# Will this change to a Trainium2 kernel pass its check?

The kernel runs 3 model parts in a row (vith, stable3, phimoe) on the 8 cores of one Trainium2 chip. It is written with Tile and Bass and kept as a source tree under src/, which a build step joins into one file. The check builds it, runs it in the instruction-level simulator with the race detector on, and compares the outputs with a reference. The source before the change passes.

## The change

~~~diff
--- a/src/common/norm.py
+++ b/src/common/norm.py
@@ -19,7 +19,8 @@
 def shift_of(env, mean, rstd):
     rows, n = rstd.shape
     shift = env.small.tile([rows, n], F32, name=f"bn_shift{n}")
-    env.nc.vector.scalar_tensor_tensor(shift[:], mean, -1.0, rstd, op0=OP.mult, op1=OP.mult)
+    env.nc.gpsimd.tensor_tensor(shift[:], mean, rstd, op=OP.mult)
+    env.nc.gpsimd.tensor_scalar_mul(shift[:], shift[:], -1.0)
     return shift[:]
 def normalize(env, out, x, mean, rstd):
     env.nc.vector.tensor_scalar(out, x, mean, rstd, OP.subtract, OP.mult)
--- a/src/phimoe/expert.py
+++ b/src/phimoe/expert.py
@@ -10,7 +10,7 @@
             last = mm.group(env, ps[:, n, :], [(turn.features(env.h_all[:, i, :], c.KT, first + n), sel[:, i, :]) for i in range(2)])
         for n in range(4):
             k = first + n
-            norm.gain_bias(env, "act" if n % 2 else "dve", hT[:, k, :], ps[:, n, :], env.consts.column("phimoe_g_m", k), env.consts.column("phimoe_b_m", k))
+            norm.gain_bias(env, "act" if first % 8 else "dve", hT[:, k, :], ps[:, n, :], env.consts.column("phimoe_g_m", k), env.consts.column("phimoe_b_m", k))
     return hT, last
 def hidden(env, e, hT, bank, copy=0):
     nc, w = env.nc, env.w_in[e][:].rearrange("p k (j m) -> p k m j", m=c.FT)
--- a/src/schedule.py
+++ b/src/schedule.py
@@ -61,7 +61,7 @@
     oproj.piece(env, c.R, 1)
     oproj.piece(env, c.R, 2)
     h2 = ln2.normalize(env, c.R)
-    warm.pe(env, 20, 7)
+    warm.pe(env, 20, 0)
     up.run(env, c.Z, [lambda: ln2.turned(env, c.R, h2), lambda: ln2.keep(env, c.R)], fold.weight_steps(env),
            lambda last: env.stream.start(moe_load.up(env, 0), after=last))
     lm_hand.open_exchanges(env)
@@ -74,7 +74,7 @@
     for m in range(3):
         sums.finish(m)
     warm.pe(env, 8, 3)
-    lm_hand.run(env, env.y0[c.Z][0:c.Z.own, :], 6)
+    lm_hand.run(env, env.y0[c.Z][0:c.Z.own, :], (6, 7))
     down.run(env, c.R)
     warm.pe(env, 8, 6)
 def stable3(env):
--- a/src/stable3/attn.py
+++ b/src/stable3/attn.py
@@ -57,8 +57,9 @@
         pt = env.bank(bank, [128, 3, 128], BF16, "mixT3")
         for n, (at, width) in enumerate(c.MIX):
             turn.block(env, pt[0:width, n, :], self.rows[:, at:at + width])
-        mm.copy(env, "act", env.mixT3[:, 0:2, self.here], pt[:, 0:2, :])
-        mm.copy(env, "dve", env.mixT3[0:64, 2, self.here], pt[0:64, 2, :])
+        engine = "dve" if self.i % 2 else "act"
+        mm.copy(env, engine, env.mixT3[:, 0:2, self.here], pt[:, 0:2, :])
+        mm.copy(env, engine, env.mixT3[0:64, 2, self.here], pt[0:64, 2, :])
 def units(env, half):
     return [Unit(env, half, pair) for pair in range(c.HEADS // PAIR)]
 
--- a/src/stable3/hand.py
+++ b/src/stable3/hand.py
@@ -8,16 +8,15 @@
     env.zT_all = [env.place("stable3.zT_all", x) for x in range(2)]
     for x in range(2):
         env.moves["zT", x] = Exchange(env, env.zT_all[x])
-def run(env, z, bank):
+def run(env, z, banks):
     mean, rstd = norm.stats_of(env, [[z[:, at:at + width] for at, width in cuts()]], c.EPS)
     zn = env.place("stable3.zn")
     norm.normalize(env, zn[:], z, mean, rstd)
-    pt = env.bank(bank, [128, c.KT, c.OWN], BF16, "zT")
     for x in range(2):
-        zT = env.place("stable3.zT", x)
-        for k in range(N * x, N * x + N):
-            turn.block(env, pt[:, k, :], turn.features(zn, c.KT, k))
-        mm.copy(env, "act" if x else "dve", zT[:], pt[:, N * x:N * x + N, :])
+        zT, pt = env.place("stable3.zT", x), env.bank(banks[x], [128, N, c.OWN], BF16, "zT")
+        for k in range(N):
+            turn.block(env, pt[:, k, :], turn.features(zn, c.KT, N * x + k))
+        mm.copy(env, "act" if x else "dve", zT[:], pt[:])
         env.moves["zT", x].gather(zT, "R p k j -> S p R k j")
 def begin_spread(env):
     env.h3T = [env.place("stable3.hT", i) for i in range(c.TILES)]
--- a/src/vith/attn.py
+++ b/src/vith/attn.py
@@ -48,12 +48,12 @@
         attend.divide(env, rows[:].rearrange("p (h e) -> p h e", h=c.HEADS), ps[:], c.HEADS, c.HD)
     def turn(self, n):
         env, rows = self.env, self.rows[n]
-        pt = env.bank((attend.SCORES[1], attend.SCORES[1] + 1)[n % 2], [128, 2, 128], BF16, "mixT")
-        turn.block(env, pt[:, 0, :], rows[:, 0:128])
-        turn.block(env, pt[0:32, 1, :], rows[:, 128:160])
+        pA, pB = (env.bank(attend.SCORES[1] + x, [128, 128], BF16, "mixT") for x in range(2))
+        turn.block(env, pA[:], rows[:, 0:128])
+        turn.block(env, pB[0:32, :], rows[:, 128:160])
         own = slice(16 * n, 16 * n + 16)
-        mm.copy(env, "act", self.sendA[:, :, own], pt[:, 0, :].rearrange("p (s b) -> p s b", b=16))
-        mm.copy(env, "dve", self.sendB[:, :, own], pt[0:32, 1, :].rearrange("p (s b) -> p s b", b=16))
+        mm.copy(env, "act", self.sendA[:, :, own], pA[:].rearrange("p (s b) -> p s b", b=16))
+        mm.copy(env, "dve", self.sendB[:, :, own], pB[0:32, :].rearrange("p (s b) -> p s b", b=16))
     def send(self):
         self.env.moves[self.g, "mix"].send(("rearrange", self.sendA, "R p S j -> S p R j", {}),
                                            ("rearrange", self.sendB, "R (x b) S j -> S (R b) x j", {"b": 16}))
--- a/src/vith/front.py
+++ b/src/vith/front.py
@@ -1,7 +1,7 @@
 from src.common import mm, norm, turn
 from src.common.env import BF16
 from src.vith import config as c
-TURN, QKV, HEADS = (0, 1, 2), (3, 4), (5, 6)
+TURN, QKV, HEADS = (0, 1, 2, 7), (3, 4), (5, 6)
 class Rows:
     def __init__(self, env, i):
         self.env, self.i = env, i
@@ -16,14 +16,14 @@
             norm.normalize(env, self.xn[:], x[:], self.mean, self.rstd)
 def turn_pair(env, pair):
     cols = slice(pair[0].i * 128, (pair[1].i + 1) * 128)
-    for first in range(0, c.KT, 4):
-        ks = range(first, min(first + 4, c.KT))
-        ps = env.bank(TURN[first // 4], [128, len(ks), 256], BF16, "hT")
+    for first in range(0, c.KT, 8):
+        ks = range(first, min(first + 8, c.KT))
+        ps = [env.bank(TURN[first // 4 + odd], [128, len(ks) // 2, 256], BF16, "hT") for odd in range(2)]
         for n, k in enumerate(ks):
             for x, rows in enumerate(pair):
-                turn.block(env, ps[:, n, x * 128:(x + 1) * 128], turn.features(rows.xn, c.KT, k))
+                turn.block(env, ps[n % 2][:, n // 2, x * 128:(x + 1) * 128], turn.features(rows.xn, c.KT, k))
         for n, k in enumerate(ks):
-            norm.gain_bias(env, "act" if k % 2 else "dve", env.hT[:, k, cols], ps[:, n, :],
+            norm.gain_bias(env, "act" if n % 2 else "dve", env.hT[:, k, cols], ps[n % 2][:, n // 2, :],
                            env.consts.column("vith_g_a", k), env.consts.column("vith_b_a", k))
 def products(env, i):
     nc, ps = env.nc, env.bank(QKV[i % 2], [128, c.QKV], name="qkv")
@@ -31,14 +31,15 @@
     for k in range(c.KT):
         nc.tensor.matmul(ps[:], env.hT[:, k, i * 128:(i + 1) * 128], env.w_qkv[:, :, k, :], start=False, stop=k == c.KT - 1)
     qk = env.place("vith.qk", i % 3)
-    mm.copy(env, "act", qk[:], ps[:, 0:320])
-    mm.copy(env, "dve", env.v[:, i, :, 0:c.HD], ps[:, 320:480].rearrange("p (h e) -> p h e", h=2))
+    engine = "dve" if i % 2 else "act"
+    mm.copy(env, engine, qk[:], ps[:, 0:320])
+    mm.copy(env, engine, env.v[:, i, :, 0:c.HD], ps[:, 320:480].rearrange("p (h e) -> p h e", h=2))
     return qk
 def heads(env, i, qk):
     pt = env.bank(HEADS[i % 2], [c.HD, 4, 128], BF16, "qkT")
     for n in range(4):
         turn.block(env, pt[:, n, :], qk[:, n * c.HD:(n + 1) * c.HD])
-    mm.copy(env, "dve" if i % 2 else "act", env.qkT[0:c.HD, :, i * 128:(i + 1) * 128], pt[:])
+    mm.copy(env, "act" if i % 2 else "dve", env.qkT[0:c.HD, :, i * 128:(i + 1) * 128], pt[:])
 def begin(env):
     env.hT, env.v = env.place("vith.hT"), env.place("vith.v")
     env.rows = r = [Rows(env, i) for i in range(c.TILES)]
--- a/src/vith/ln2.py
+++ b/src/vith/ln2.py
@@ -3,12 +3,15 @@
 from src.common.exchange import Exchange
 from src.vith import config as c
 def normalize(env, g):
-    x1 = env.x1[g][:].rearrange("p n d -> p (n d)")[:, 0:c.DIM]
-    mean, rstd = norm.stats_of(env, [[x1[:, at:at + width] for at, width in c.cuts()]], c.EPS)
-    h2, half = env.place(g.buf("h2")), c.DIM // 2
+    mean, rstd = norm.stats_of(env, [[x[:] for x in env.x1[g]]], c.EPS)
+    h2 = env.place(g.buf("h2"))
     shift = norm.shift_of(env, mean, rstd)
-    norm.apply(env, "act", h2[:, 0:half], x1[:, 0:half], rstd, shift)
-    norm.normalize(env, h2[:, half:], x1[:, half:], mean, rstd)
+    for n, (at, width) in enumerate(c.cuts()):
+        out, x = h2[:, at:at + width], env.x1[g][n][:]
+        if n == 0:
+            norm.apply(env, "act", out, x, rstd, shift)
+        else:
+            norm.normalize(env, out, x, mean, rstd)
     return h2
 def open_exchanges(env, g):
     env.h2T_all[g] = [env.place(g.buf("h2T_all"), x) for x in range(2)]
@@ -16,21 +19,23 @@
         env.moves[g, "h2T", x] = Exchange(env, env.h2T_all[g][x])
 def turned(env, g, h2):
     n = c.KT // 2
-    pt = env.bank(6 if g is c.Z else 7, [128, c.KT, g.own], BF16, "h2T")
-    for k in range(c.KT):
-        turn.block(env, pt[:, k, :], turn.features(h2, c.KT, k))
     for x in range(2):
         h2T = env.place(g.buf("h2T"), x)
+        ps = [env.bank(bank, [128, n, g.own], BF16, "h2T") for bank in (6 if g is c.Z else 2, 7)]
         for k in range(n):
-            norm.gain_bias(env, "act" if k % 2 else "dve", h2T[:, k, :], pt[:, n * x + k, :],
+            turn.block(env, ps[k % 2][:, k, :], turn.features(h2, c.KT, n * x + k))
+        for k in range(n):
+            norm.gain_bias(env, "act" if k % 2 else "dve", h2T[:, k, :], ps[k % 2][:, k, :],
                            env.consts.column("vith_g_m", n * x + k), env.consts.column("vith_b_m", n * x + k))
         env.moves[g, "h2T", x].gather(h2T, "R p k j -> S p R k j")
 def keep(env, g):
-    x1 = env.x1[g][:].rearrange("p n d -> p (n d)")[:, 0:c.DIM]
     hi, lo = env.x1_parts[g]
-    mm.copy(env, "act", hi[0:g.own, :], x1)
-    env.nc.vector.tensor_sub(lo[0:g.own, :], x1, hi[0:g.own, :])
-    env.nc.vector.tensor_add(lo[0:g.own, :], lo[0:g.own, :], env.b_down[0:g.own, :])
+    for n, (at, width) in enumerate(c.cuts()):
+        cols = (slice(0, g.own), slice(at, at + width))
+        mm.copy(env, "act", hi[cols], env.x1[g][n][:])
+        env.nc.vector.tensor_sub(lo[cols], env.x1[g][n][:], hi[cols])
+    own = slice(0, g.own)
+    env.nc.vector.tensor_add(lo[own, :], lo[own, :], env.b_down[own, :])
 def clear(env, g):
     env.x1_parts[g] = env.place(g.buf("x1_hi")), env.place(g.buf("x1_lo"))
     for part in env.x1_parts[g]:
--- a/src/vith/oproj.py
+++ b/src/vith/oproj.py
@@ -1,9 +1,9 @@
 from src.vith import config as c
 def begin(env, g):
-    env.x1[g] = env.bank(0 if g is c.Z else 3, [g.own, 3, 512], name="x1")
+    env.x1[g] = [env.bank((0 if g is c.Z else 3) + n, [g.own, width], name="x1") for n, (_, width) in enumerate(c.cuts())]
 def piece(env, g, n):
     nc, (gotA, gotB), (at, width) = env.nc, env.got_mix[g], c.cuts()[n]
-    out, cols = env.x1[g][:, n, 0:width], slice(at, at + width)
+    out, cols = env.x1[g][n][:], slice(at, at + width)
     nc.tensor.matmul(out, env.consts.ones[0:1, 0:g.own], env.b_o[:, cols], start=True, stop=False)
     nc.tensor.matmul(out, env.consts.ident[0:g.own, 0:g.own], env.x_own[g][:, cols], start=False, stop=False)
     for r in range(8):
--- a/src/vith/up.py
+++ b/src/vith/up.py
@@ -2,7 +2,7 @@
 from src.common import mm
 from src.vith import config as c
 ACT = mybir.ActivationFunctionType
-BANKS = {c.Z: (6, 0, 1, 2, 3), c.R: (6, 3, 6, 3, 6)}
+BANKS = {c.Z: (6, 0, 1, 3, 4), c.R: (6, 3, 6, 3, 6)}
 class Up:
     def __init__(self, env, g):
         self.env, self.g = env, g
~~~

## Review

The diff moves PSUM banks in front.py, ln2.py, attn.py, hand.py and up.py. Which lines of src/ take a bank through env.bank or warm the tensor engine through warm.pe, and with which bank numbers?

~~~text
$ grep -rnE '\.bank\(|def bank|warm\.pe|BANKS|SCORES|TURN\b|HEADS =|QKV\b.*=' src
src/stable3/reduce.py:14:            ps = env.bank(banks[(3 * side + n) % len(banks)], [32, width], name="y1")
src/stable3/hand.py:15:    pt = env.bank(bank, [128, c.KT, c.OWN], BF16, "zT")
src/stable3/attn.py:17:        ps = env.bank(attend.SCORES[n], [128, PAIR, 512], name="s_tr3")
src/stable3/attn.py:24:        ps = self.env.bank(bank, [128, PAIR, 256], name="max_row3")
src/stable3/attn.py:35:        ps = env.bank(attend.WEIGHTS[j % 2], [128, PAIR, 256], name="s_rt3")
src/stable3/attn.py:50:        ps = env.bank(bank, [128, c.HEADS, c.HD + 1], name="mix3")
src/stable3/attn.py:57:        pt = env.bank(bank, [128, 3, 128], BF16, "mixT3")
src/stable3/fold.py:22:            self.ps = env.bank(self.banks[n], [128, c.WIDTH], F32, "bias3")
src/stable3/qkv.py:12:            ps[n] = env.bank(self.banks[n], [128, c.WIDTH], name="qkv3")
src/stable3/qkv.py:24:        pt = env.bank(bank, [c.HD, 2 * c.HEADS, 128], BF16, "qkT3")
src/stable3/oproj.py:15:            ps = env.bank(banks[(2 * n + i) % len(banks)], [128, width], name="o3")
src/schedule.py:37:    warm.pe(env, 22, 7)
src/schedule.py:64:    warm.pe(env, 20, 7)
src/schedule.py:76:    warm.pe(env, 8, 3)
src/schedule.py:79:    warm.pe(env, 8, 6)
src/schedule.py:92:    warm.pe(env, 10, 2)
src/schedule.py:101:    warm.pe(env, 20, 0)
src/common/warm.py:8:    ps = env.bank(bank, [P, 512], name="warm")
src/common/arena.py:60:    def bank(self, first, shape, dtype, name="ps"):
src/common/env.py:22:    def bank(self, first, shape, dtype=F32, name="ps"):
src/common/env.py:23:        return self.arena.bank(first, shape, dtype, name)
src/common/attend.py:8:SCORES, WEIGHTS, ROWS, MIX = (0, 2), (4, 5), 6, 7
src/vith/down.py:4:BANKS = (4, 5, 7)
src/vith/down.py:13:            ps = env.bank(BANKS[(g.tiles * m + n) % 3], [128, width], name="down")
src/vith/reduce.py:11:        ps, cols = env.bank(self.banks[m], [g.own, width], name="y0"), slice(at, at + width)
src/vith/config.py:5:QKV = 3 * HEADS * HD
src/vith/ln2.py:19:    pt = env.bank(6 if g is c.Z else 7, [128, c.KT, g.own], BF16, "h2T")
src/vith/front.py:4:TURN, QKV, HEADS = (0, 1, 2), (3, 4), (5, 6)
src/vith/front.py:21:        ps = env.bank(TURN[first // 4], [128, len(ks), 256], BF16, "hT")
src/vith/front.py:29:    nc, ps = env.nc, env.bank(QKV[i % 2], [128, c.QKV], name="qkv")
src/vith/front.py:38:    pt = env.bank(HEADS[i % 2], [c.HD, 4, 128], BF16, "qkT")
src/vith/attn.py:20:        ps = env.bank(attend.SCORES[n % 2], [128, 2, 512], name="s_tr")
src/vith/attn.py:26:        ps = env.bank(attend.ROWS, [128, len(self.heads), g.tokens], name="max_row")
src/vith/attn.py:34:        ps = env.bank(attend.WEIGHTS[j % 2], [128, n, self.g.tokens], name="s_rt")
src/vith/attn.py:44:        ps = env.bank((attend.MIX, attend.SCORES[0])[n % 2], [128, c.HEADS, c.HD + 1], name="mix")
src/vith/attn.py:51:        pt = env.bank((attend.SCORES[1], attend.SCORES[1] + 1)[n % 2], [128, 2, 128], BF16, "mixT")
src/vith/up.py:5:BANKS = {c.Z: (6, 0, 1, 2, 3), c.R: (6, 3, 6, 3, 6)}
src/vith/up.py:14:            self.ps[f] = env.bank(BANKS[g][f], [128, 8, g.own], name="up")
src/vith/oproj.py:3:    env.x1[g] = env.bank(0 if g is c.Z else 3, [g.own, 3, 512], name="x1")
src/phimoe/expert.py:8:        ps = env.bank(banks[first // 4 % len(banks)], [128, 4, 2 * c.CHUNK], name="hT3")
(46 lines in all)
~~~

The grep listed the bank takers: schedule.py warms at 37, 64, 76, 79, 92 and 101, and arena.py:60 defines bank; the print stops short of the 46 lines. How does arena.py lay out a bank, and does it release an earlier holder?

~~~text
$ cat -n src/common/arena.py | sed -n '1,80p'
1	import random
2	from dataclasses import dataclass
3	from concourse import mybir
4	from src.common import clock
5	BANK = 2048
6	GRAIN = 64
7	@dataclass(frozen=True)
8	class Buf:
9	    name: str
10	    shape: tuple
11	    dtype: object
12	    first: str
13	    last: str
14	    copies: int = 1
15	    @property
16	    def bytes(self):
17	        n = mybir.dt.size(self.dtype)
18	        for d in self.shape[1:]:
19	            n *= d
20	        return -(-n // GRAIN) * GRAIN
21	    @property
22	    def life(self):
23	        return clock.at(self.first), clock.at(self.last)
24	def _fit(bufs):
25	    placed, offsets = [], {}
26	    for b in bufs:
27	        size, (lo, hi) = b.bytes * b.copies, b.life
28	        assert lo <= hi, f"{b.name}: lives backwards"
29	        at = 0
30	        for o, n in sorted((o, n) for o, n, (s, e) in placed if s <= hi and lo <= e):
31	            if at + size <= o:
32	                break
33	            at = max(at, o + n)
34	        placed.append((at, size, (lo, hi)))
35	        offsets[b.name] = at
36	    return offsets, max(o + n for o, n, _ in placed)
37	def solve(bufs, limit):
38	    rng = random.Random(1)
39	    by_size = sorted(bufs, key=lambda b: (-b.bytes * b.copies, b.name))
40	    best = _fit(by_size)
41	    for _ in range(400):
42	        if best[1] <= limit:
43	            break
44	        best = min(best, _fit(sorted(by_size, key=lambda b: -b.bytes * b.copies * rng.uniform(0.5, 2))), key=lambda f: f[1])
45	    assert best[1] <= limit, f"the buffers need {best[1]} bytes of {limit}"
46	    return best
47	class Arena:
48	    def __init__(self, sbuf, psum, bufs, limit):
49	        self.sbuf, self.psum = sbuf, psum
50	        self.bufs = {b.name: b for b in bufs}
51	        assert len(self.bufs) == len(bufs), "two buffers of one name"
52	        self.offsets, self.peak = solve(bufs, limit)
53	        self.count = 0
54	    def place(self, name, copy=0):
55	        b = self.bufs[name]
56	        assert 0 <= copy < b.copies
57	        self.count += 1
58	        label = f"{name.replace('.', '_')}_{self.count}"
59	        return self.sbuf.tile(list(b.shape), b.dtype, name=label, tag=label, offset=self.offsets[name] + copy * b.bytes)
60	    def bank(self, first, shape, dtype, name="ps"):
61	        self.count += 1
62	        label = f"{name}_{self.count}"
63	        return self.psum.tile(list(shape), dtype, name=label, tag=label, offset=first * BANK)
~~~

arena.py:60-63 makes each bank a fresh tile at first * 2048 bytes; these lines hold no release. From the schedule.py hunks: in which order do oproj, ln2, warm, up, fold and hand run?

~~~text
$ cat -n src/schedule.py | sed -n '24,103p'
24	        begin(env)
25	        vith(env)
26	        stable3(env)
27	        phimoe(env)
28	def begin(env):
29	    env.consts = k = Consts(env)
30	    warm.begin(env)
31	    env.stream.start([k.columns_load(0)] + load.first(env) + [k.columns_load(1)] + lm_load.qkv(env) + load.rest(env) + lm_load.rest(env)
32	                     + moe_load.gates(env))
33	    load.own_rows(env)
34	    env.qkT = env.place("vith.qkT")
35	    attend.pad(env, env.qkT, 2)
36	    k.make_columns(0)
37	    warm.pe(env, 22, 7)
38	    front.begin(env)
39	def constants(env):
40	    env.consts.rest()
41	    env.consts.make_columns(1)
42	    fold.columns(env)
43	    for g in c.GROUPS:
44	        attn.open_exchange(env, g)
45	    route.constants(env)
46	def vith(env):
47	    front.run(env, constants)
48	    for g in c.GROUPS:
49	        ln2.open_exchanges(env, g)
50	        ln2.clear(env, g)
51	    attn.run(env, fold.Bias(env, (attend.MIX, *attend.WEIGHTS)).steps())
52	    for g in c.GROUPS:
53	        oproj.begin(env, g)
54	    for n in range(3):
55	        oproj.piece(env, c.Z, n)
56	    h2 = ln2.normalize(env, c.Z)
57	    oproj.piece(env, c.R, 0)
58	    ln2.turned(env, c.Z, h2)
59	    down.open_exchanges(env, c.Z)
60	    ln2.keep(env, c.Z)
61	    oproj.piece(env, c.R, 1)
62	    oproj.piece(env, c.R, 2)
63	    h2 = ln2.normalize(env, c.R)
64	    warm.pe(env, 20, 7)
65	    up.run(env, c.Z, [lambda: ln2.turned(env, c.R, h2), lambda: ln2.keep(env, c.R)], fold.weight_steps(env),
66	           lambda last: env.stream.start(moe_load.up(env, 0), after=last))
67	    lm_hand.open_exchanges(env)
68	    down.open_exchanges(env, c.R)
69	    layer.begin(env)
70	    sums = reduce.Reduce(env, c.Z, (0, 1, 2))
71	    down.run(env, c.Z, [lambda m=m: sums.begin(m) for m in range(3)])
72	    up.run(env, c.R)
73	    moe.prepare(env)
74	    for m in range(3):
75	        sums.finish(m)
76	    warm.pe(env, 8, 3)
77	    lm_hand.run(env, env.y0[c.Z][0:c.Z.own, :], 6)
78	    down.run(env, c.R)
79	    warm.pe(env, 8, 6)
80	def stable3(env):
81	    moe.load_flag(env)
82	    for half in range(2):
83	        lm_oproj.open_exchanges(env, half)
84	    moe_hand.open_exchange(env)
85	    moe.open_exchanges(env)
86	    lm_reduce.begin(env)
87	    env.rank0.publish(env.outs[0], env.y0[c.Z][0:c.Z.own, :], 2, 4)
88	    last = layer.first_half(env, reduce.Reduce(env, c.R, (6, 7, 6)).all)
89	    env.stream.start(moe_load.up(env, 1), after=last)
90	    env.rank0.store()
91	    layer.second_half(env)
92	    warm.pe(env, 10, 2)
93	    lm_reduce.run(env, env.y0[c.Z], 0, (0, 1, 2, 3))
94	    layer.second_oproj(env, 0)
95	    moe_hand.run(env)
96	    layer.second_oproj(env, 1)
97	    env.rank0.publish(env.outs[0], env.y0[c.R][0:c.R.own, :], 0, 2)
98	    env.rank0.publish(env.outs[1], env.y1[0][0:32, :], 0, 2)
99	    env.rank0.store()
100	def phimoe(env):
101	    warm.pe(env, 20, 0)
102	    last = moe.first(env)
103	    env.stream.start(moe_load.down(env), after=last)
~~~

schedule.py:52-66 shows oproj.begin taking both groups' x1 first, and keep for c.R handed to up.run as a step at line 65, while up.py's BANKS for c.Z now reaches banks 3 and 4 of x1[c.R]. When does up.py allocate each bank relative to the steps?

~~~text
$ cat -n src/vith/up.py | sed -n '1,60p'
1	from concourse import mybir
2	from src.common import mm
3	from src.vith import config as c
4	ACT = mybir.ActivationFunctionType
5	BANKS = {c.Z: (6, 0, 1, 2, 3), c.R: (6, 3, 6, 3, 6)}
6	class Up:
7	    def __init__(self, env, g):
8	        self.env, self.g = env, g
9	        env.hidT[g] = env.place(g.buf("hidT"))
10	        self.ps = {}
11	    def half(self, f, x):
12	        env, g, n = self.env, self.g, c.KT // 2
13	        if x == 0:
14	            self.ps[f] = env.bank(BANKS[g][f], [128, 8, g.own], name="up")
15	        w = env.w_up[:].rearrange("p k (m f) -> p k f m", f=c.FT)
16	        for k in range(n):
17	            self.last = env.nc.tensor.matmul(self.ps[f][:], w[:, n * x + k, f, :], env.h2T_all[g][x][:, :, k, :], start=x == 0 and k == 0, stop=x == 1 and k == n - 1)
18	    def gelu(self, f):
19	        g = self.g
20	        out = self.env.hidT[g][:, f, :].rearrange("p (i s b) -> p s i b", i=g.tiles, s=8)
21	        self.env.nc.scalar.activation(out, self.ps[f][:].rearrange("p s (i b) -> p s i b", b=16), ACT.Gelu_apprx_tanh,
22	                                      bias=self.env.consts.column("vith_b_up", f))
23	def run(env, g, between=(), fillers=(), middle=None):
24	    up, fillers = Up(env, g), list(fillers)
25	    if g is c.R:
26	        for f in range(c.FT):
27	            up.half(f, 0)
28	            up.half(f, 1)
29	            up.gelu(f)
30	        return
31	    for x in range(2):
32	        for f in range(c.FT):
33	            up.half(f, x)
34	            if x == 0 and f < len(between):
35	                between[f]()
36	            if x == 1:
37	                up.gelu(f)
38	            if fillers:
39	                fillers.pop(0)()
40	        if x == 0 and middle:
41	            middle(up.last)
42	    for filler in fillers:
43	        filler()
~~~

up.py:31-39 allocates banks 6 and 0, runs turned and then keep after f 0 and 1, and takes 3 and 4 only at f 3 and 4, after that last x1[c.R] read printed. From the norm.py hunk: what do stats_of, shift_of, apply and gain_bias read?

~~~text
$ cat -n src/common/norm.py | sed -n '1,50p'
1	from concourse import mybir
2	from src.common.env import F32
3	OP = mybir.AluOpType
4	ACT = mybir.ActivationFunctionType
5	def pieces(x, width, step):
6	    return [x[:, c:c + step] for c in range(0, width, step)]
7	def stats_of(env, xs, eps):
8	    nc, rows, n = env.nc, xs[0][0].shape[0], len(xs)
9	    mv = env.small.tile([rows, n, 2], F32, name=f"bn_mv{n}")
10	    for i, parts in enumerate(xs):
11	        part = env.small.tile([rows, len(parts), 6], F32, name="bn_part")
12	        for m, x in enumerate(parts):
13	            nc.vector.bn_stats(part[:, m, :], x)
14	        nc.vector.bn_aggr(mv[:, i, :], part[:])
15	    rstd = env.small.tile([rows, n], F32, name=f"bn_rstd{n}")
16	    nc.vector.tensor_scalar_add(rstd[:], mv[:, :, 1], eps)
17	    nc.gpsimd.tensor_tensor(rstd[:], rstd[:], env.consts.neg_half[:rows, 0:1].to_broadcast([rows, n]), op=OP.pow)
18	    return mv[:, :, 0], rstd[:]
19	def shift_of(env, mean, rstd):
20	    rows, n = rstd.shape
21	    shift = env.small.tile([rows, n], F32, name=f"bn_shift{n}")
22	    env.nc.vector.scalar_tensor_tensor(shift[:], mean, -1.0, rstd, op0=OP.mult, op1=OP.mult)
23	    return shift[:]
24	def normalize(env, out, x, mean, rstd):
25	    env.nc.vector.tensor_scalar(out, x, mean, rstd, OP.subtract, OP.mult)
26	def apply(env, engine, out, x, scale, shift):
27	    if engine == "act":
28	        env.nc.scalar.activation(out, x, ACT.Identity, bias=shift, scale=scale)
29	    else:
30	        env.nc.vector.tensor_scalar(out, x, scale, shift, OP.mult, OP.add)
31	def gain_bias(env, engine, out, x, gain, bias):
32	    apply(env, engine, out, x, gain, bias)
~~~

norm.py:7-32 shows what the four functions read; the diff also turns env.x1[g] into a list and moves shift_of to gpsimd. Which lines of src/ use env.x1, shift_of or the gpsimd engine, and could any treat x1 as one tile?

~~~text
$ grep -rnE '\.x1\[|shift_of|gpsimd|lm_hand\.run|env\.x1\b' src
src/stable3/reduce.py:7:        env.nc.gpsimd.memset(y1[rows, :], 0.0)
src/stable3/layer.py:9:    env.nc.gpsimd.memset(env.v3[:, :, :, c.HD:c.HD + 1], 1.0)
src/stable3/layer.py:12:    env.nc.gpsimd.memset(env.mixT3[64:128, 2, :], 0.0)
src/stable3/layer.py:13:    env.nc.gpsimd.memset(env.w_o3[64:128, 2, :], 0.0)
src/stable3/fold.py:10:    env.nc.gpsimd.memset(b[:], 0.0)
src/stable3/fold.py:12:    env.nc.gpsimd.tensor_copy(b[:, :, 0], env.consts.columns[:, at:at + 2 * c.KT])
src/schedule.py:22:    env.x1, env.x1_parts, env.h2T_all, env.hidT, env.got, env.y0, env.got_mix, env.got3, env.w_in = {}, {}, {}, {}, {}, {}, {}, {}, {}
src/schedule.py:77:    lm_hand.run(env, env.y0[c.Z][0:c.Z.own, :], 6)
src/common/norm.py:17:    nc.gpsimd.tensor_tensor(rstd[:], rstd[:], env.consts.neg_half[:rows, 0:1].to_broadcast([rows, n]), op=OP.pow)
src/common/norm.py:19:def shift_of(env, mean, rstd):
src/common/warm.py:6:    env.nc.gpsimd.memset(env.zeros[:], 0.0)
src/common/consts.py:30:        nc.gpsimd.memset(self.ident[:], 0.0)
src/common/consts.py:33:        nc.gpsimd.memset(self.neg_half[:], -0.5)
src/common/consts.py:34:        nc.gpsimd.memset(self.ones[:], 1.0)
src/common/consts.py:39:        nc.gpsimd.tensor_scalar_mul(self.neg_ident[:], self.ident[:], -1.0)
src/common/consts.py:41:        nc.gpsimd.memset(self.sel[:], 0.0)
src/common/consts.py:46:        nc.gpsimd.memset(self.strips[:], 0.0)
src/common/consts.py:48:            nc.gpsimd.memset(self.strips[p:p + 1, :], 1.0)
src/common/consts.py:51:            self.env.nc.gpsimd.affine_select(out=ap, in_=ap, compare_op=OP.not_equal, fill=1.0, base=-first,
src/common/consts.py:54:        self.env.nc.gpsimd.memset(tile[:], 0.0)
src/common/consts.py:55:        self.env.nc.gpsimd.affine_select(out=tile[:], in_=tile[:], compare_op=OP.is_ge, fill=MASKED, base=0,
src/common/consts.py:76:        self.env.nc.gpsimd.tensor_copy(self.columns[:, cols], self.raw[part][:, cols])
src/common/attend.py:10:    env.nc.gpsimd.memset(qkT[64:128, :, :], 0.0)
src/common/attend.py:11:    env.nc.gpsimd.memset(qkT[ROW:ROW + 1, heads:2 * heads, :], 1.0)
src/vith/reduce.py:8:            env.nc.gpsimd.memset(y0[c.Z.own:, :], 0.0)
src/vith/ln2.py:6:    x1 = env.x1[g][:].rearrange("p n d -> p (n d)")[:, 0:c.DIM]
src/vith/ln2.py:9:    shift = norm.shift_of(env, mean, rstd)
src/vith/ln2.py:29:    x1 = env.x1[g][:].rearrange("p n d -> p (n d)")[:, 0:c.DIM]
src/vith/ln2.py:39:                env.nc.gpsimd.memset(part[row:row * 2, :], 0.0)
src/vith/front.py:14:            norm.apply(env, "act", self.xn[:], x[:], self.rstd, norm.shift_of(env, self.mean, self.rstd))
src/vith/oproj.py:3:    env.x1[g] = env.bank(0 if g is c.Z else 3, [g.own, 3, 512], name="x1")
src/vith/oproj.py:6:    out, cols = env.x1[g][:, n, 0:width], slice(at, at + width)
src/phimoe/route.py:11:    nc.gpsimd.memset(env.all_ones[:], 1.0)
src/phimoe/route.py:12:    nc.gpsimd.affine_select(out=env.upper[:], in_=env.all_ones[:], compare_op=OP.is_ge, fill=0.0, base=0, pattern=[[1, 128]], channel_multiplier=-1)
src/phimoe/route.py:13:    nc.gpsimd.iota(env.iota[:], pattern=[[1, c.CHUNK]], base=0, channel_multiplier=0, allow_small_or_imprecise_dtypes=True)
~~~

The grep printed env.x1 tile uses in ln2.py:6, 29 and oproj.py:3, 6, which the diff rewrites; norm.py:17 already runs gpsimd beside shift_of. From the attn.py hunk: which tiles hold banks 2 and 3 around turn, and do fillers hold 7, 4, 5 meanwhile?

~~~text
$ cat -n src/vith/attn.py | sed -n '8,87p'
8	    def __init__(self, env, g, heads):
9	        self.env, self.g, self.heads = env, g, heads
10	        self.q, self.k = env.qkT, env.qkT[:, c.HEADS:, :]
11	    def fronts(self):
12	        self.m = self.env.small.tile([128, len(self.heads), self.g.tiles], BF16, name="row_max")
13	        return [lambda x=x, n=n: self._front(x, n) for x in range(len(self.heads)) for n in range(self.g.tiles)]
14	    def backs(self):
15	        if self.heads[0] == 0:
16	            self.env.pT[self.g] = self.env.place(self.g.buf("pT"))
17	        return [lambda j=j: self._back(j) for j in range(c.TILES)]
18	    def _front(self, x, n):
19	        env, h, here = self.env, self.heads[x], slice((self.g.first + n) * 128, (self.g.first + n + 1) * 128)
20	        ps = env.bank(attend.SCORES[n % 2], [128, 2, 512], name="s_tr")
21	        for y in range(2):
22	            env.nc.tensor.matmul(ps[:, y, 0:384], self.q[:, h, here], self.k[:, h, y * 384:(y + 1) * 384], start=True, stop=True)
23	        attend.row_max(env, self.m[:, x, n:n + 1], ps[:, :, 0:384])
24	    def rows(self):
25	        env, g, first = self.env, self.g, self.heads[0]
26	        ps = env.bank(attend.ROWS, [128, len(self.heads), g.tokens], name="max_row")
27	        row = ps[attend.ROW:attend.ROW + 1, :, :]
28	        for x in range(len(self.heads)):
29	            for n in range(g.tiles):
30	                attend.max_to_row(env, row[:, x, n * 128:(n + 1) * 128], self.m[:, x, n:n + 1])
31	        mm.copy(env, "act", self.q[attend.ROW:attend.ROW + 1, first:first + len(self.heads), g.cols], row)
32	    def _back(self, j):
33	        env, first, n = self.env, self.heads[0], len(self.heads)
34	        ps = env.bank(attend.WEIGHTS[j % 2], [128, n, self.g.tokens], name="s_rt")
35	        for x, h in enumerate(self.heads):
36	            env.nc.tensor.matmul(ps[:, x, :], self.k[:, h, j * 128:(j + 1) * 128], self.q[:, h, self.g.cols], start=True, stop=True)
37	        attend.weights(env, env.pT[self.g][:, first:first + n, j, :], ps[:], c.SCALE)
38	class Mix:
39	    def __init__(self, env, g):
40	        self.env, self.g, self.rows = env, g, {}
41	        self.sendA, self.sendB = env.place(g.buf("mixA")), env.place(g.buf("mixB"))
42	    def values(self, n):
43	        env, pT = self.env, self.env.pT[self.g]
44	        ps = env.bank((attend.MIX, attend.SCORES[0])[n % 2], [128, c.HEADS, c.HD + 1], name="mix")
45	        for h in range(c.HEADS):
46	            mm.group(env, ps[:, h, :], [(pT[:, h, j, n * 128:(n + 1) * 128], env.v[:, j, h, :]) for j in range(c.TILES)])
47	        rows = self.rows[n] = env.place("vith.mix", n % 3)
48	        attend.divide(env, rows[:].rearrange("p (h e) -> p h e", h=c.HEADS), ps[:], c.HEADS, c.HD)
49	    def turn(self, n):
50	        env, rows = self.env, self.rows[n]
51	        pt = env.bank((attend.SCORES[1], attend.SCORES[1] + 1)[n % 2], [128, 2, 128], BF16, "mixT")
52	        turn.block(env, pt[:, 0, :], rows[:, 0:128])
53	        turn.block(env, pt[0:32, 1, :], rows[:, 128:160])
54	        own = slice(16 * n, 16 * n + 16)
55	        mm.copy(env, "act", self.sendA[:, :, own], pt[:, 0, :].rearrange("p (s b) -> p s b", b=16))
56	        mm.copy(env, "dve", self.sendB[:, :, own], pt[0:32, 1, :].rearrange("p (s b) -> p s b", b=16))
57	    def send(self):
58	        self.env.moves[self.g, "mix"].send(("rearrange", self.sendA, "R p S j -> S p R j", {}),
59	                                           ("rearrange", self.sendB, "R (x b) S j -> S (R b) x j", {"b": 16}))
60	def open_exchange(env, g):
61	    env.got_mix[g] = env.place(g.buf("gotA")), env.place(g.buf("gotB"))
62	    env.moves[g, "mix"] = Exchange(env, *env.got_mix[g])
63	def run(env, fillers):
64	    env.pT = {}
65	    z0, z1, r = Unit(env, c.Z, (0,)), Unit(env, c.Z, (1,)), Unit(env, c.R, (0, 1))
66	    attend.weave(z0.fronts(), fillers)
67	    front = z1.fronts()
68	    front[0]()
69	    z0.rows()
70	    attend.weave(front[1:], z0.backs())
71	    front = r.fronts()
72	    front[0]()
73	    z1.rows()
74	    attend.weave(front[1:], z1.backs())
75	    z, back = Mix(env, c.Z), r.backs()
76	    z.values(0)
77	    r.rows()
78	    z.values(1)
79	    for n in range(4):
80	        back[n]()
81	        z.turn(n)
82	        if n < 2:
83	            z.values(n + 2)
84	    z.send()
85	    back[4]()
86	    back[5]()
87	    mm.load_table(env, ACT.Gelu_apprx_tanh)
~~~

attn.py:49-56 and 75-86 show mixT filled and read within turn, after the last s_tr fronts; fillers ride only on line 66. Front.py's len(ks)//2 and ln2.py's widths depend on sizes: what are KT, DIM, FT, cuts, OWN and N?

~~~text
$ grep -rnE '^ *(DIM|KT|FT|HEADS|HD|TILES|OWN|P|N|CUTS|EPS|MIX)\b.*=|def cuts|return \[\(|range\(0, DIM|own\b.*=|self\.own|Group\(|tiles:|"vith\.(h2|x1|hid|Z|R)|x1_hi|x1_lo|"stable3\.z' src
src/stable3/config.py:2:TILES, KT = 4, HALF // 128
src/stable3/config.py:3:HEADS, HD, ROPE = 4, 80, 10
src/stable3/config.py:5:EPS, SCALE = 1e-6, 0.111803399
src/stable3/config.py:6:OWN = 64
src/stable3/config.py:7:MIX = ((0, 128), (128, 128), (256, 64))
src/stable3/hand.py:6:N = c.KT // 2
src/stable3/hand.py:8:    env.zT_all = [env.place("stable3.zT_all", x) for x in range(2)]
src/stable3/hand.py:13:    zn = env.place("stable3.zn")
src/stable3/hand.py:17:        zT = env.place("stable3.zT", x)
src/stable3/plan.py:11:    Buf("stable3.zn", (c.OWN, c.HALF), BF16, "stable3.hand", "stable3.hand"),
src/stable3/plan.py:12:    Buf("stable3.zT", (P, c.KT // 2, c.OWN), BF16, "stable3.hand", "stable3.hand", 2),
src/stable3/plan.py:13:    Buf("stable3.zT_all", (P, 8, c.KT // 2, c.OWN), BF16, "vith.up.z", "stable3.qkv", 2),
src/stable3/oproj.py:4:CUTS = ((0, 512), (512, 512), (1024, 256))
src/schedule.py:71:    down.run(env, c.Z, [lambda m=m: sums.begin(m) for m in range(3)])
src/schedule.py:103:    env.stream.start(moe_load.down(env), after=last)
src/common/env.py:5:P = 128
src/vith/down.py:8:        env.moves[g, "down", m] = Exchange(env, env.got[g][m][:, :, 0:width])
src/vith/down.py:16:        env.moves[g, "down", m].scatter(part[:, :, 0:width], "R (S b) i d -> S (R b) i d", b=16)
src/vith/reduce.py:11:        ps, cols = env.bank(self.banks[m], [g.own, width], name="y0"), slice(at, at + width)
src/vith/reduce.py:13:            env.nc.tensor.matmul(ps[:], env.consts.ident[:, 0:g.own], x1[:, cols], start=n == 0, stop=False)
src/vith/reduce.py:18:            env.nc.tensor.matmul(self.ps[m][:], env.consts.window(i, g.own), env.got[g][m][:, i, 0:width], start=False, stop=i == g.tiles - 1)
src/vith/config.py:3:TILES, KT = TOKENS // 128, DIM // 128
src/vith/config.py:4:HEADS, HD = 2, 80
src/vith/config.py:7:EPS, SCALE = 1e-6, 0.111803399
src/vith/config.py:12:    tiles: int
src/vith/config.py:24:Z, R = Group("z", 2, 4), Group("r", 0, 2)
src/vith/config.py:26:def cuts(width=DIM, step=512):
src/vith/config.py:27:    return [(c, min(step, width - c)) for c in range(0, width, step)]
src/vith/ln2.py:35:    env.x1_parts[g] = env.place(g.buf("x1_hi")), env.place(g.buf("x1_lo"))
src/vith/attn.py:54:        own = slice(16 * n, 16 * n + 16)
src/vith/attn.py:55:        mm.copy(env, "act", self.sendA[:, :, own], pt[:, 0, :].rearrange("p (s b) -> p s b", b=16))
src/vith/attn.py:56:        mm.copy(env, "dve", self.sendB[:, :, own], pt[0:32, 1, :].rearrange("p (s b) -> p s b", b=16))
src/vith/plan.py:33:        Buf(g.buf("x1_hi"), (P, c.DIM), BF16, "vith.attn.z", at("reduce")),
src/vith/plan.py:34:        Buf(g.buf("x1_lo"), (P, c.DIM), BF16, "vith.attn.z", at("reduce")),
src/vith/up.py:14:            self.ps[f] = env.bank(BANKS[g][f], [128, 8, g.own], name="up")
src/vith/load.py:15:    env.b_o, env.b_down = env.place("vith.b_o"), env.place("vith.b_down")
src/vith/load.py:16:    env.w_up, env.w_down = env.place("vith.w_up"), env.place("vith.w_down")
src/vith/load.py:28:    env.x_own = {}
src/vith/load.py:30:        env.x_own[g] = env.place(g.buf("x_own"))
src/vith/load.py:32:            env.nc.sync.dma_start(out=env.x_own[g][16 * n:16 * n + 16, :], in_=rows[g.first + n, core, :, :])
(51 lines in all)
~~~

config.py:24-27 gives Z 4 tiles, R 2, and cuts of at most 512 columns, hand.py:6 N is KT // 2, and up.py:14 takes one bank; these lines showed neither DIM nor down's use of bank 7. From the front.py hunk: what runs between turn_pair's banks 0, 1, 2 and 7, and which tiles does Rows hold?

~~~text
$ cat -n src/vith/front.py | sed -n '1,75p'
1	from src.common import mm, norm, turn
2	from src.common.env import BF16
3	from src.vith import config as c
4	TURN, QKV, HEADS = (0, 1, 2), (3, 4), (5, 6)
5	class Rows:
6	    def __init__(self, env, i):
7	        self.env, self.i = env, i
8	    def stats(self):
9	        self.mean, self.rstd = norm.stats_of(self.env, [norm.pieces(self.env.x[self.i], c.DIM, 320)], c.EPS)
10	    def normalize(self, engine="act"):
11	        env, x = self.env, self.env.x[self.i]
12	        self.xn = env.place("vith.xn", self.i % 4)
13	        if engine == "act":
14	            norm.apply(env, "act", self.xn[:], x[:], self.rstd, norm.shift_of(env, self.mean, self.rstd))
15	        else:
16	            norm.normalize(env, self.xn[:], x[:], self.mean, self.rstd)
17	def turn_pair(env, pair):
18	    cols = slice(pair[0].i * 128, (pair[1].i + 1) * 128)
19	    for first in range(0, c.KT, 4):
20	        ks = range(first, min(first + 4, c.KT))
21	        ps = env.bank(TURN[first // 4], [128, len(ks), 256], BF16, "hT")
22	        for n, k in enumerate(ks):
23	            for x, rows in enumerate(pair):
24	                turn.block(env, ps[:, n, x * 128:(x + 1) * 128], turn.features(rows.xn, c.KT, k))
25	        for n, k in enumerate(ks):
26	            norm.gain_bias(env, "act" if k % 2 else "dve", env.hT[:, k, cols], ps[:, n, :],
27	                           env.consts.column("vith_g_a", k), env.consts.column("vith_b_a", k))
28	def products(env, i):
29	    nc, ps = env.nc, env.bank(QKV[i % 2], [128, c.QKV], name="qkv")
30	    nc.tensor.matmul(ps[:], env.consts.ones[:], env.b_qkv[:], start=True, stop=False)
31	    for k in range(c.KT):
32	        nc.tensor.matmul(ps[:], env.hT[:, k, i * 128:(i + 1) * 128], env.w_qkv[:, :, k, :], start=False, stop=k == c.KT - 1)
33	    qk = env.place("vith.qk", i % 3)
34	    mm.copy(env, "act", qk[:], ps[:, 0:320])
35	    mm.copy(env, "dve", env.v[:, i, :, 0:c.HD], ps[:, 320:480].rearrange("p (h e) -> p h e", h=2))
36	    return qk
37	def heads(env, i, qk):
38	    pt = env.bank(HEADS[i % 2], [c.HD, 4, 128], BF16, "qkT")
39	    for n in range(4):
40	        turn.block(env, pt[:, n, :], qk[:, n * c.HD:(n + 1) * c.HD])
41	    mm.copy(env, "dve" if i % 2 else "act", env.qkT[0:c.HD, :, i * 128:(i + 1) * 128], pt[:])
42	def begin(env):
43	    env.hT, env.v = env.place("vith.hT"), env.place("vith.v")
44	    env.rows = r = [Rows(env, i) for i in range(c.TILES)]
45	    r[0].stats()
46	    r[1].stats()
47	    r[0].normalize("dve")
48	    r[1].normalize("dve")
49	def run(env, constants):
50	    r, qk = env.rows, {}
51	    turn_pair(env, r[0:2])
52	    r[2].stats()
53	    r[3].stats()
54	    r[2].normalize()
55	    qk[0] = products(env, 0)
56	    r[3].normalize()
57	    qk[1] = products(env, 1)
58	    r[4].stats()
59	    turn_pair(env, r[2:4])
60	    heads(env, 0, qk[0])
61	    r[5].stats()
62	    constants(env)
63	    r[4].normalize()
64	    env.nc.vector.memset(env.v[:, :, :, c.HD:c.HD + 1], 1.0)
65	    qk[2] = products(env, 2)
66	    heads(env, 1, qk[1])
67	    r[5].normalize()
68	    qk[3] = products(env, 3)
69	    turn_pair(env, r[4:6])
70	    heads(env, 2, qk[2])
71	    for i in (4, 5):
72	        qk[i] = products(env, i)
73	        heads(env, i - 1, qk[i - 1])
74	    heads(env, 5, qk[5])
~~~

front.py:17-27 fills and reads each turn_pair bank inside that function, and Rows holds mean, rstd and xn from env.small or place; constants at 62 puts gpsimd work before r[4].normalize. From the diff's gather and the ln2.py Exchange import: which engine sends, waits and counts, and could gpsimd block?

~~~text
$ cat -n src/common/exchange.py | sed -n '1,70p'
1	import concourse.bass as bass
2	from src.common.env import CORES
3	GROUPS = [list(range(CORES))]
4	def whole(x):
5	    return x if isinstance(x, bass.AP) else x[:]
6	class Exchange:
7	    count = 0
8	    def __init__(self, env, *dsts):
9	        self.env, self.dsts = env, [whole(d) for d in dsts]
10	        Exchange.count += 1
11	        with env.tc.collective(replica_groups=GROUPS, shared_outs=self.dsts, sems=1, stream=f"exchange{Exchange.count}") as self.cc:
12	            (self.sem,) = self.cc.sems
13	            self.cc.wait_entry_barrier(synchronizes=self.dsts)
14	    def send(self, *moves):
15	        total = 0
16	        for dst, (kind, src, pattern, sizes) in zip(self.dsts, moves, strict=True):
17	            total += self.cc.remote_dma_broadcast_einops(dst, whole(src), remote_sem=self.sem, sizes=sizes, **{kind: pattern})
18	        self.cc.wait_inc(self.sem, total, acquire=self.dsts)
19	    def gather(self, src, pattern, **sizes):
20	        self.send(("repeat", src, pattern, sizes))
21	    def scatter(self, src, pattern, **sizes):
22	        self.send(("rearrange", src, pattern, sizes))
~~~

exchange.py:11-18 opens a collective under a stream name of its own and calls wait_entry_barrier, the broadcasts and wait_inc; those lines name no engine and print no gpsimd wait. The first bank list was cut at 40. Over src/, what are the remaining env.bank calls, notably under phimoe for moe.prepare at schedule.py:73, and what are DIM and HALF?

~~~text
$ grep -rnE 'env\.bank\(|^[A-Z_, ]*\b(DIM|HALF|FT)\b[A-Z_, ]* = |def prepare' src
src/stable3/reduce.py:14:            ps = env.bank(banks[(3 * side + n) % len(banks)], [32, width], name="y1")
src/stable3/config.py:1:TOKENS, DIM, HALF = 512, 2560, 1280
src/stable3/hand.py:15:    pt = env.bank(bank, [128, c.KT, c.OWN], BF16, "zT")
src/stable3/attn.py:17:        ps = env.bank(attend.SCORES[n], [128, PAIR, 512], name="s_tr3")
src/stable3/attn.py:24:        ps = self.env.bank(bank, [128, PAIR, 256], name="max_row3")
src/stable3/attn.py:35:        ps = env.bank(attend.WEIGHTS[j % 2], [128, PAIR, 256], name="s_rt3")
src/stable3/attn.py:50:        ps = env.bank(bank, [128, c.HEADS, c.HD + 1], name="mix3")
src/stable3/attn.py:57:        pt = env.bank(bank, [128, 3, 128], BF16, "mixT3")
src/stable3/fold.py:22:            self.ps = env.bank(self.banks[n], [128, c.WIDTH], F32, "bias3")
src/stable3/qkv.py:12:            ps[n] = env.bank(self.banks[n], [128, c.WIDTH], name="qkv3")
src/stable3/qkv.py:24:        pt = env.bank(bank, [c.HD, 2 * c.HEADS, 128], BF16, "qkT3")
src/stable3/oproj.py:15:            ps = env.bank(banks[(2 * n + i) % len(banks)], [128, width], name="o3")
src/common/warm.py:8:    ps = env.bank(bank, [P, 512], name="warm")
src/vith/down.py:13:            ps = env.bank(BANKS[(g.tiles * m + n) % 3], [128, width], name="down")
src/vith/reduce.py:11:        ps, cols = env.bank(self.banks[m], [g.own, width], name="y0"), slice(at, at + width)
src/vith/config.py:2:TOKENS, DIM = 768, 1280
src/vith/config.py:6:FF, FT = 640, 5
src/vith/ln2.py:19:    pt = env.bank(6 if g is c.Z else 7, [128, c.KT, g.own], BF16, "h2T")
src/vith/front.py:21:        ps = env.bank(TURN[first // 4], [128, len(ks), 256], BF16, "hT")
src/vith/front.py:29:    nc, ps = env.nc, env.bank(QKV[i % 2], [128, c.QKV], name="qkv")
src/vith/front.py:38:    pt = env.bank(HEADS[i % 2], [c.HD, 4, 128], BF16, "qkT")
src/vith/attn.py:20:        ps = env.bank(attend.SCORES[n % 2], [128, 2, 512], name="s_tr")
src/vith/attn.py:26:        ps = env.bank(attend.ROWS, [128, len(self.heads), g.tokens], name="max_row")
src/vith/attn.py:34:        ps = env.bank(attend.WEIGHTS[j % 2], [128, n, self.g.tokens], name="s_rt")
src/vith/attn.py:44:        ps = env.bank((attend.MIX, attend.SCORES[0])[n % 2], [128, c.HEADS, c.HD + 1], name="mix")
src/vith/attn.py:51:        pt = env.bank((attend.SCORES[1], attend.SCORES[1] + 1)[n % 2], [128, 2, 128], BF16, "mixT")
src/vith/up.py:14:            self.ps[f] = env.bank(BANKS[g][f], [128, 8, g.own], name="up")
src/vith/oproj.py:3:    env.x1[g] = env.bank(0 if g is c.Z else 3, [g.own, 3, 512], name="x1")
src/phimoe/config.py:1:TOKENS, DIM, KT = 256, 2048, 16
src/phimoe/config.py:6:FT = 7
src/phimoe/config.py:8:HALF = DIM // HALVES
src/phimoe/expert.py:8:        ps = env.bank(banks[first // 4 % len(banks)], [128, 4, 2 * c.CHUNK], name="hT3")
src/phimoe/expert.py:17:    ps = env.bank(bank, [128, c.FT, c.CHUNK], name="up3")
src/phimoe/expert.py:28:    ps = env.bank(bank, [2 * c.CHUNK, 512], name="down3")
src/phimoe/expert.py:35:    ps = env.bank(bank, [128, 512], name="back3")
src/phimoe/layer.py:5:def prepare(env):
src/phimoe/layer.py:35:        ps, at = env.bank(2 * half + n, [c.OWN, 512], name="y2"), half * c.HALF + n * 512
src/phimoe/route.py:21:    ps = env.bank(bank, [128, 3, c.EXPERTS], F32, "route")
src/phimoe/route.py:35:    pt = env.bank(bank, [2 * c.CHUNK, 2, 128], BF16, "back")
~~~

Those 39 lines complete the bank list: phimoe's prepare starts at layer.py:5, and phimoe takes banks in expert.py, layer.py and route.py; DIM 1280 gives vith KT 10, HALF 1280 gives stable3 KT 10. From the hand.py hunk and down.py:13: is bank 7 written and drained within down.run before hand takes it?

~~~text
$ cat -n src/vith/down.py | sed -n '1,40p'
1	from src.common import mm
2	from src.common.exchange import Exchange
3	from src.vith import config as c
4	BANKS = (4, 5, 7)
5	def open_exchanges(env, g):
6	    env.got[g] = [env.place(g.buf("got"), m) for m in range(3)]
7	    for m, (_, width) in enumerate(c.cuts()):
8	        env.moves[g, "down", m] = Exchange(env, env.got[g][m][:, :, 0:width])
9	def run(env, g, between=()):
10	    for m, (at, width) in enumerate(c.cuts()):
11	        part = env.place(g.buf("part"), m)
12	        for n in range(g.tiles):
13	            ps = env.bank(BANKS[(g.tiles * m + n) % 3], [128, width], name="down")
14	            mm.group(env, ps[:], [(env.hidT[g][:, f, n * 128:(n + 1) * 128], env.w_down[:, f, at:at + width]) for f in range(c.FT)])
15	            mm.copy(env, "act" if n % 2 else "dve", part[:, n, 0:width], ps[:])
16	        env.moves[g, "down", m].scatter(part[:, :, 0:width], "R (S b) i d -> S (R b) i d", b=16)
17	        if m < len(between):
18	            between[m]()
~~~

down.py:12-16 shows each bank from (4, 5, 7) filled, copied out and dropped within the loop, so hand's bank 7 follows down's finished readers. Does the check agree that the rearranged banks keep every reader ahead of the next writer?

## Verdict

1. The change splits several PSUM tiles over more banks, swaps some copying engines, and moves shift_of to gpsimd. arena.py:60-63 places each bank tile at first * 2048 bytes.
2. Heaviest risk: up for c.Z takes banks 3 and 4, which hold x1[c.R]. up.py:31-39 runs turned after f 0 and keep after f 1; banks 3 and 4 come at f 3 and 4. oproj and normalize ran earlier (schedule.py:61-63), so no x1[c.R] read follows.
3. turned for c.R uses 2 and 7. The new up list has no 2; keep for c.Z at schedule.py:60 ended x1[c.Z], so warm may take 0.
4. Front: KT is 1280/128 = 10, giving groups of 8 and 2; four k by 256 columns by 2 bytes is 2048. front.py fills and drains banks 0, 1, 2, 7 locally. attn.turn takes 2 and 3 after the fronts.
5. Hand takes 6 and 7 after up for c.R and down for c.Z copied theirs (up.py:26-29, down.py:12-16).
6. norm.py:17 already computes rstd on gpsimd; negating the product gives the same shift. exchange.py prints no gpsimd wait. Which engine the collective stream blocks, and Tile's own release code, were not read: open, but likely harmless.
7. The engine swaps of the copies and of gain_bias leave operands unchanged.

Forecast: passes.

## The check

~~~text
tile_stack_vith_stable3_phimoe.py: 44 modules, 1480 lines
Relative error of output 0 in the simulator: 3.467e-03
Relative error of output 1 in the simulator: 5.079e-03
Relative error of output 2 in the simulator: 6.134e-03
1 passed
~~~

## What the pass rests on

The check passed with relative errors 3.467e-03, 5.079e-03 and 6.134e-03, so the banks hold. The safety seems to rest on up.py:5 against keep. Where do Tile's sources define what a later tile at an overlapping offset waits for?

~~~text
$ grep -rnE 'overlap|release|tile slot|offset:' lib/concourse/tile.py
(library or docs, not printed)
~~~

The lines found in lib/concourse/tile.py do not state when an overlapped tile is let go. Which library files and lines describe releasing a tile placed at an explicit offset?

~~~text
$ grep -rnE 'offset=|explicit offset|overlapping tile|last (use|access|reader)|released? (when|after|at|once|before)|waiting for tile slot' lib/concourse
(library or docs, not printed)
~~~

tile_autobufs.py:1178 concerns automatic buffers; the other lines found did not show the release rule. In docs/, which page and lines say what happens to a tile when another is placed over its bytes, and when it is released?

~~~text
$ grep -rnE 'offset|release|tile slot|still in use|stale' docs
(library or docs, not printed)
~~~

That listing pointed to docs/trainium-docs/programming-models/02-tile.md:46-54, which says overlapping tiles may be placed and that Tile adds waits for a first write. What does it say about a later read of the earlier tile once its bytes are overwritten?

~~~text
$ cat -n docs/trainium-docs/programming-models/02-tile.md | sed -n '44,76p'
(library or docs, not printed)
~~~

02-tile.md:48 says of tiles placed with offset=, which may overlap, that the first write of one is held until the tiles written before it on its bytes were used for the last time. Whether that closes a cycle depends on instruction order: does src/ fix the order with manual_schedule, or set pool or priority options?

~~~text
$ grep -rnE 'manual_schedule|priority|tile_pool|psum_pool|sbuf_pool|reuse_waits|TileContext|schedule=' src
src/main.py:15:def tile_stack_vith_stable3_phimoe_kernel(tc: tile.TileContext, ins: dict, outs: list) -> None:
src/schedule.py:16:    sbuf = stack.enter_context(tc.tile_pool(name="arena", bufs=1))
src/schedule.py:17:    psum = stack.enter_context(tc.tile_pool(name="banks", bufs=1, space=bass.MemoryType.PSUM))
src/schedule.py:18:    env.small = stack.enter_context(tc.tile_pool(name="small", bufs=4))
src/schedule.py:23:    with tc.manual_schedule(engines={PE, ACT, DVE, POOL}):
~~~

schedule.py:23 fixes the order of PE, ACT, DVE and POOL by manual_schedule, so program order on each of them stands. With bank 3 moved from f 3 to f 0 in up.py:5, does the wait for x1[c.R]'s last reader close a cycle?

The order of up.py:5 against the steps at up.py:34-35 guards x1[c.R] in bank 3: it is taken at f 3, after turned and keep. Exchanging banks 6 and 3 makes the first matmul of f 0 wait for keep's last read of x1[c.R]'s tile in bank 3. On the scalar engine keep's copy stands behind turned's gain_bias, which needs turned's transposes, which stand behind that matmul on the tensor engine. Because schedule.py:23 fixes these orders, Tile's scheduler should find a cycle and refuse the build as a deadlock.

~~~diff
--- a/src/vith/up.py
+++ b/src/vith/up.py
@@ -2,7 +2,7 @@
 from src.common import mm
 from src.vith import config as c
 ACT = mybir.ActivationFunctionType
-BANKS = {c.Z: (6, 0, 1, 3, 4), c.R: (6, 3, 6, 3, 6)}
+BANKS = {c.Z: (3, 0, 1, 6, 4), c.R: (6, 3, 6, 3, 6)}
 class Up:
     def __init__(self, env, g):
         self.env, self.g = env, g
~~~

A deadlock at the build is likely: the scheduler should report the tensor engine's first up matmul waiting for the x1 tile of c.R in bank 3, with keep behind turned on the scalar engine; no simulator run should follow.

~~~text
tile_stack_vith_stable3_phimoe.py: 44 modules, 1480 lines
E   concourse.bass_interp.DeadlockException: Deadlock detected!
E   Tile phimoe_w_down_368_3045 (needed by I-5140, InstRemoteWaitInc from src/common/stream.py:12) is waiting for a slot of tag 'phimoe_w_down_368' (without tag= or offset=, a tile's tag is its name) of pool 'arena' (bufs=1); live tiles on the bytes of that tag's free slots: stable3_w_lo_16_127.
E   Tile up_176_1186 (needed by I-1187, InstMatmult from src/vith/up.py:17) is waiting for a slot of tag 'up_176' (without tag= or offset=, a tile's tag is its name) of pool 'banks' (bufs=1); live tiles on the bytes of that tag's free slots: x1_160_1005.
E   If tiles on the same bytes must be live at the same time, give one of them other bytes, for example with offset= or a larger ring window.
Core 0 deadlocked waiting for tile slot phimoe_w_down_368_3045 (space=SB, bytes=2097152, tag=Some("phimoe_w_down_368_arena_95")) in I-5140
Core 0 deadlocked waiting for tile slot up_176_1186 (space=PSUM, bytes=262144, tag=Some("up_176_banks_98")) in I-1187
(cores stuck: [0]; every core's waits and its program are in check.log)
1 failed
~~~

## Why

In src/vith/up.py, the changed list gives c.Z's up tiles banks 3 and 4, where x1[c.R] lay, at f 3 and f 4. The steps turned and keep for c.R run after f 0 and f 1, so keep's reads are written ahead of both tiles' first matmuls. With banks 6 and 3 exchanged, the build ended in a deadlock: an up matmul at up.py:17 waited for a slot on whose bytes an x1 tile was live. The message also lists a wait for phimoe_w_down and names neither keep nor turned, so the cycle through them is inferred from source order. The passing run does not isolate the other hunks. In these runs, c.Z's up tile in bank 3 held when taken after keep for c.R, and deadlocked at the build when taken before turned and keep.

Read before the verdict: src/common/arena.py:1-80, src/schedule.py:24-103, src/vith/up.py:1-60, src/common/norm.py:1-50, src/vith/attn.py:8-87, src/vith/front.py:1-75, src/common/exchange.py:1-70, src/vith/down.py:1-40.
